# Will this change to a Trainium2 kernel pass its check?

The kernel runs 3 model parts in a row (gte, moonl, ernie) on the 8 cores of one Trainium2 chip. It is written with Tile and Bass and kept as a source tree under src/, which a build step joins into one file. The check builds it, runs it in the instruction-level simulator with the race detector on, and compares the outputs with a reference. The source before the change passes.

## The change

~~~diff
--- a/src/common/exchange.py
+++ b/src/common/exchange.py
@@ -8,4 +8,7 @@
     send(cc, sem, out, mine, "repeat", "R p f -> S p R f")
 def scatter(cc, sem, out, mine):
     send(cc, sem, out, mine, "rearrange", "R p S f -> S p R f")
+def credit(cc, sem):
+    told = cc.remote_sem_update_broadcast(cc.sems[sem])
+    cc.wait_inc(cc.sems[sem], told.ins.remote_sem_inc(), block_collective=True)
 
--- a/src/ernie/load.py
+++ b/src/ernie/load.py
@@ -44,7 +44,8 @@
             else:
                 nc.vector.wait_ge(s.pe[0], i + 1)
                 nc.vector.tensor_copy(p.kt[:, u, :], both[:, 0:1408]).then_inc(s.dve[0], 1)
-        done[(s.pe[0], n)] = whole(*(p.k[u] for u in seqs), c.ident, *a.pair[2:4])
+        done[(s.pe[0], n)] = whole(*(p.k[u] for u in seqs), c.ident, *a.pair[2 : 2 + min(2, n)])
         done[(s.dve[0], (n + 1) // 2)] = whole(p.kt, a.pair[2])
-        done[(s.act[0], n // 2)] = whole(p.kt, a.pair[3])
+        if n > 1:
+            done[(s.act[0], n // 2)] = whole(p.kt, a.pair[3])
 
--- a/src/ernie/mix.py
+++ b/src/ernie/mix.py
@@ -18,6 +18,7 @@
     parts, stat, done = p.z_all[:].rearrange("p (b g) (k i) -> p g b k i", g=2, k=8), a.bank(2)[:, 0:24], {}
     with tc.tile_critical(name="ernie_norm", done=done):
         clock.keep(nc, c, a.bank(3), 4)
+        nc.sync.wait_ge(s.dve[0], 1)
         nc.vector.tensor_tensor(p.z[:].rearrange("p k (b i) -> p b k i", b=4), parts[:, 0], parts[:, 1], OP.add).then_inc(s.dve[0], 1)
         nc.scalar.wait_ge(s.dve[0], 1)
         nc.scalar.activation(p.sq[:], p.z[:], ACT.Square).then_inc(s.act[0], 1)
--- a/src/gte/attend.py
+++ b/src/gte/attend.py
@@ -4,8 +4,8 @@
 from src.gte.config import SCALE, TILE_COL, TILE_ROWS
 from src.gte.project import GROUPS, angles, chunk
 OP, ACT, AX = mybir.AluOpType, mybir.ActivationFunctionType, mybir.AxisListType
-LATE_BANK = (6, 7, 6, 7, 6, 7)
-ORDER = "S0 S1 L0 S2 L1 T0 S3 L2 T1 S4 L3 T2 S5 L4 T3 L5 S6 M0 M1 M2 T4 S7 M3 T5 S8 M4 T6 M5 T7 M6 T8 M7 M8"
+LATE_BANK = (6, 7, 6, 4, 7, 6)
+ORDER = "L0 L1 S0 S1 L3 S2 T0 S3 L2 T1 S4 L4 T2 S5 L5 T3 S6 M0 M1 M2 T4 S7 M3 T5 S8 M4 T6 M5 T7 M6 T8 M7 M8"
 PARTS = ((0, 3, 6, slice(0, 320)), (1, 6, 7, slice(0, 320)), (2, 8, 6, slice(0, 256)), (2, 9, 7, slice(256, 320)))
 def tile_scores(nc, p, a, s, n):
     h, i = n // 3, n % 3
@@ -20,8 +20,8 @@
     last.then_inc(s.pe[0], 1)
 def late_projection(nc, c, p, a, s, n):
     bank = a.bank(LATE_BANK[n])
-    if n >= 2:
-        nc.tensor.wait_ge((s.dve[3], s.dve[3], s.dve[3], s.act[2])[n - 2], (2, 4, 6, 1)[n - 2])
+    if n in (2, 4, 5):
+        nc.tensor.wait_ge(s.dve[3], {2: 2, 4: 4, 5: 6}[n])
     if n < 3:
         chunk(nc, p, bank[:, 0:320], GROUPS[n][1], GROUPS[n][2], 1).then_inc(s.pe[3], 1)
         return
@@ -39,6 +39,8 @@
     rows, out, one = TILE_ROWS[i], turned_tile(a, n), dict(stop=True, skip_group_check=True)
     q = slice(TILE_COL[i], TILE_COL[i] + rows)
     nc.tensor.wait_ge(s.dve[1], n + 1)
+    if n == 0:
+        nc.tensor.wait_ge(s.act[2], 1)
     if n < 7:
         nc.tensor.wait_ge(s.act[0], n)
     for j in range(5):
@@ -103,13 +105,14 @@
     for k in range(1, 4):
         scaled(nc, p, a, s, k)
 def weights(nc, p, a, s):
+    values(nc, p, a, s, 0)
     for n in range(9):
         h, i = n // 3, n % 3
         nc.scalar.wait_ge(s.pe[1], n + 1)
         out = p.pt[h][:, :, TILE_COL[i] : TILE_COL[i] + TILE_ROWS[i]]
         nc.scalar.activation(out, turned_tile(a, n), ACT.Exp, scale=SCALE).then_inc(s.act[0], 1)
-        if n in (1, 2, 3):
-            values(nc, p, a, s, n - 1)
+        if n in (1, 2):
+            values(nc, p, a, s, n)
         for k in ((0,) if n == 4 else (1,) if n == 6 else (2, 3) if n == 8 else ()):
             h, tiles, bank, cols = PARTS[k]
             nc.scalar.wait_ge(s.pe[2], tiles)
@@ -138,7 +141,7 @@
         done[(s.pe[0], 9)] = whole(*p.qz, *p.kt, *a.pair[0:2])
         done[(s.pe[1], 9)] = whole(*p.qz, *p.kt, c.ones, *p.diag, *a.pair[0:3])
         done[(s.pe[2], 9)] = whole(p.va, *p.pt, a.pair[3])
-        done[(s.pe[3], 6)] = whole(p.wk, p.wq, p.wv, p.xt, p.xq, p.bv, a.pair[3])
+        done[(s.pe[3], 6)] = whole(p.wk, p.wq, p.wv, p.xt, p.xq, p.bv, *a.pair[2:4])
         done[(s.dve[0], 9)] = whole(p.negm, *a.pair[0:2])
         done[(s.dve[1], 9)] = whole(c.ident, p.negm, *p.diag)
         done[(s.dve[2], 2)] = whole(p.mix_send[0])
@@ -147,5 +150,5 @@
         done[(s.pool[0], 2)] = whole(p.kt[1], *p.t)
         done[(s.act[0], 9)] = whole(*p.pt, *a.pair[0:3])
         done[(s.act[1], 8)] = whole(*p.rec, a.pair[3])
-        done[(s.act[2], 3)] = whole(p.va, a.pair[3])
+        done[(s.act[2], 3)] = whole(p.va, *a.pair[2:4])
 
--- a/src/gte/project.py
+++ b/src/gte/project.py
@@ -1,6 +1,7 @@
 from concourse import mybir
 from src.common import stream
 from src.common.order import whole
+from src.gte.rows import half
 OP = mybir.AluOpType
 GROUPS = ((0, "k", slice(0, 320)), (2, "k", slice(320, 640)), (4, "q", slice(0, 320)))
 def chunk(nc, p, out, what, cols, m):
@@ -10,8 +11,21 @@
     return last
 def angles(p, what):
     return (p.bcol[:, 3:6], p.cst) if what == "k" else (p.bcol[:, 0:3], p.csq)
+def turn_angles(nc, c, p, a, s, pid):
+    for i in range(2):
+        bank = a.bank_bf(5 + i)[:, 0:640]
+        for t in range(5):
+            last = nc.tensor.transpose(bank[:, 128 * t : 128 * t + 128], p.cs4[:, i, t, :], c.ident[:])
+        last.then_inc(s.pe[2], 1)
+        out = p.cst[:, i : i + 1, :].rearrange("p o (s i) -> p o s i", i=80)
+        nc.scalar.wait_ge(s.pe[2], 1 + i)
+        nc.scalar.copy(out[:, 0, :, 64:80], bank[:, 0:128].rearrange("p (s i) -> p s i", i=16)).then_inc(s.act[0], 1)
+        nc.scalar.copy(out[:, 0, :, 0:64], bank[:, 128:640].rearrange("p (s i) -> p s i", i=64)).then_inc(s.act[0], 1)
+    nc.vector.wait_ge(s.act[0], 4)
+    nc.vector.tensor_copy(p.csq[:].rearrange("p k (s i) -> p k s i", i=40), half(p.cst[:], pid)).then_inc(s.dve[2], 1)
 def turns(nc, p, a, s):
     stt = nc.vector.scalar_tensor_tensor
+    nc.vector.wait_ge(s.dve[2], 2)
     for g, (first, what, cols) in enumerate(GROUPS):
         b, cs = angles(p, what)
         t = p.t[2 * (g % 2) : 2 * (g % 2) + 2]
@@ -34,8 +48,7 @@
     last.then_inc(s.pe[1], 1)
     nc.vector.wait_ge(s.pe[1], 1)
     nc.vector.tensor_copy(p.bcol[:], a.bank(7)[:, 0:6]).then_inc(s.dve[2], 1)
-    nc.vector.wait_ge(s.dve[2], 1)
-def run(tc, nc, c, p, a, s, loads):
+def run(tc, nc, c, p, a, s, pid, loads):
     done = {}
     with tc.tile_critical(name="gte_project", done=done):
         stream.issue(nc, s.load, loads)
@@ -43,15 +56,20 @@
         nc.gpsimd.memset(p.va[:, :, :, 64:128], 1.0).then_inc(s.pool[1], 1)
         for first, what, cols in GROUPS:
             for i, m in enumerate((0, 2)):
+                if first + i == 5:
+                    nc.tensor.wait_ge(s.act[0], 2)
                 chunk(nc, p, a.bank(first + i)[:, 0:320], what, cols, m).then_inc(s.pe[0], 1)
                 if first == i == 0:
                     biases(nc, c, p, a, s)
+                    turn_angles(nc, c, p, a, s, pid)
         turns(nc, p, a, s)
         done[(s.pe[0], 6)] = whole(p.wk, p.wq, p.xt, p.xq, *a.pair[0:3])
         done[(s.dve[0], 4)] = whole(*a.pair[0:2])
-        done[(s.dve[0], 6)] = whole(p.bcol, p.cst, p.csq, a.pair[2])
+        done[(s.dve[0], 6)] = whole(p.cst, p.csq, a.pair[2])
         done[(s.pe[1], 1)] = whole(p.brow, c.ones, a.pair[3])
-        done[(s.dve[2], 1)] = whole(p.bcol, a.pair[3])
+        done[(s.pe[2], 2)] = whole(p.cs4, c.ident, *a.pair[2:4])
+        done[(s.act[0], 4)] = whole(p.cst, *a.pair[2:4])
+        done[(s.dve[2], 2)] = whole(p.bcol, p.csq, a.pair[3])
         done[(s.dve[1], 1)] = whole(p.qz[0])
         done[(s.dve[1], 2)] = whole(p.qz[1], *p.t)
         done[(s.pool[0], 2)] = whole(p.kt[0], *p.t)
--- a/src/gte/rows.py
+++ b/src/gte/rows.py
@@ -12,6 +12,8 @@
 def own_order(t, ap):
     blocks = ap.rearrange("p k (s i) -> p k s i", i=80)
     return blocks[:, :, :, 64:80] if t == 0 else blocks[:, :, 2 * t - 2 : 2 * t, 0:64]
+def half(ap, pid):
+    return ap.rearrange("p k (s i) -> p k s i", i=80)[:, :, :, bass.ds(40 * (pid % 2), 40)]
 def split(t, ap):
     return ap.rearrange("p k (s i) -> p k s i", i=16 if t == 0 else 64)
 def swap_halves(engine, w):
@@ -37,16 +39,6 @@
         else:
             nc.vector.wait_ge(turned, t + 1)
             nc.vector.tensor_copy(out, src).then_inc(s.dve[0], 1)
-    nc.tensor.wait_ge(ready, 5)
-    for i in range(2):
-        bank = a.bank_bf(5 + i)[:, 0:640]
-        for t in range(5):
-            last = nc.tensor.transpose(bank[:, 128 * t : 128 * t + 128], p.cs4[:, i, t, :], c.ident[:])
-        last.then_inc(turned, 1)
-        out = p.cst[:, i : i + 1, :].rearrange("p o (s i) -> p o s i", i=80)
-        nc.scalar.wait_ge(turned, 6 + i)
-        nc.scalar.copy(out[:, 0, :, 64:80], bank[:, 0:128].rearrange("p (s i) -> p s i", i=16)).then_inc(s.act[0], 1)
-        nc.scalar.copy(out[:, 0, :, 0:64], bank[:, 128:640].rearrange("p (s i) -> p s i", i=64)).then_inc(s.act[0], 1)
 def spread_angles(nc, p, s):
     cos, sin = (p.cs4[:, i].rearrange("p t (h two e) -> p t h two e", two=2, e=32) for i in range(2))
     flat = p.cs4[:, 0].rearrange("p t (q e) -> p t q e", e=32)
@@ -71,11 +63,9 @@
     for half, t in ((slice(64, 128), p.qz[0]), (slice(0, 64), p.qz[1]), (slice(64, 128), p.qz[2]), (slice(64, 128), p.kt[1]), (slice(0, 128), p.negm)):
         nc.vector.memset(t[half, :], 0.0).then_inc(s.dve[2], 1)
 def pick(nc, p, s, pid):
-    nc.vector.wait_ge(s.act[0], 6)
+    nc.vector.wait_ge(s.act[0], 2)
     nc.vector.wait_ge(s.dve[0], 3)
-    half = lambda ap: ap.rearrange("p k (s i) -> p k s i", i=80)[:, :, :, bass.ds(40 * (pid % 2), 40)]
-    nc.vector.tensor_copy(p.xq[:].rearrange("p k (s i) -> p k s i", i=40), half(p.xt[:])).then_inc(s.dve[1], 1)
-    nc.vector.tensor_copy(p.csq[:].rearrange("p k (s i) -> p k s i", i=40), half(p.cst[:])).then_inc(s.dve[1], 1)
+    nc.vector.tensor_copy(p.xq[:].rearrange("p k (s i) -> p k s i", i=40), half(p.xt[:], pid)).then_inc(s.dve[1], 1)
 def run(tc, nc, c, p, a, s, ins, pid):
     todo, done = loads(p, ins), {}
     with tc.tile_critical(name="gte_rows", done=done):
@@ -95,12 +85,11 @@
         done[(s.angle[0], 16)] = done[(s.angle[1], 16)] = whole(p.cs)
         done[(s.pool[0], 5)] = whole(c.ones, c.ident, p.cs, p.cs4)
         done[(s.pool[1], 4)] = whole(p.wq)
-        done[(s.pe[0], 7)] = whole(p.rows, c.ident, p.cs4, c.ones, *a.pair)
+        done[(s.pe[0], 5)] = whole(p.rows, c.ident, c.ones, *a.pair)
         done[(s.act[0], 2)] = whole(p.xt, a.pair[1], a.pair[0])
-        done[(s.act[0], 6)] = whole(p.cst, *a.pair[2:4])
         done[(s.dve[0], 3)] = whole(p.xt, *a.pair[0:3])
         done[(s.dve[1], 4)] = whole(p.wk)
         done[(s.dve[1], 8)] = whole(p.brow)
-        done[(s.dve[1], 10)] = whole(p.xq, p.csq)
+        done[(s.dve[1], 9)] = whole(p.xq)
         done[(s.dve[2], 5)] = whole(*p.qz, p.kt[1], p.negm)
 
--- a/src/moonl/attend.py
+++ b/src/moonl/attend.py
@@ -66,10 +66,9 @@
         nc.scalar.activation(out, a.bank(3 + n % 3)[:, 0 : 128 * i + 128], ACT.Exp, scale=SCALE).then_inc(s.act[0], 1)
         if n in (4, 5):
             nc.scalar.wait_ge(s.pe[2], n - 1)
-            inverse(nc, s, p.rec[n - 4][:, 0, :], a.bank(n + 2)[64:128, 256:512], 2 * n - 7)
+            inverse(nc, s, p.rec[0][:, n - 4, :], a.bank(n + 2)[64:128, 256:512], 2 * n - 7)
     nc.scalar.wait_ge(s.pe[2], 8)
-    for h in range(2):
-        inverse(nc, s, p.rec[h][:, 1, :], a.bank(2)[64:128, 256 * h : 256 * h + 256], 2 * h + 5)
+    inverse(nc, s, p.rec[1][:].rearrange("p h q -> p (h q)"), a.bank(2)[64:128], 5)
 def inverse(nc, s, out, total, first):
     nc.scalar.activation(out, total, ACT.Ln).then_inc(s.act[1], 1)
     nc.scalar.wait_ge(s.act[1], first)
@@ -77,10 +76,10 @@
 def scaled(nc, p, a, s):
     for k in range(4):
         h, late = k % 2, k < 2
-        nc.vector.wait_ge(s.act[1], 2 * k + 2)
+        nc.vector.wait_ge(s.act[1], min(2 * k + 2, 6))
         out = p.mix_send[64 * h : 64 * h + 64].rearrange("p s i -> p (s i)")[:, 256 if late else 0 : 512 if late else 256]
         src = a.bank(6 + h)[0:64, 256:512] if late else a.bank(2)[0:64, 256 * h : 256 * h + 256]
-        nc.vector.tensor_tensor(out, src, p.rec[h][:, k // 2, :], OP.mult).then_inc(s.dve[2], 1)
+        nc.vector.tensor_tensor(out, src, p.rec[k // 2][:, h, :], OP.mult).then_inc(s.dve[2], 1)
 def run(tc, nc, c, p, a, s, loads):
     done = {}
     with tc.tile_critical(name="moonl_attend", done=done):
@@ -97,5 +96,5 @@
         done[(s.dve[1], 8)] = whole(c.ident, p.negm, *p.diag)
         done[(s.dve[2], 4)] = whole(p.mix_send, *p.rec, a.pair[1], a.pair[3])
         done[(s.act[0], 8)] = whole(*p.pt, *a.pair[1:3])
-        done[(s.act[1], 8)] = whole(*p.rec, a.pair[1], a.pair[3])
+        done[(s.act[1], 6)] = whole(*p.rec, a.pair[1], a.pair[3])
 
--- a/src/moonl/project.py
+++ b/src/moonl/project.py
@@ -4,7 +4,6 @@
 OP = mybir.AluOpType
 def matmuls(nc, c, p, a, s):
     h, lk = ([t[:].rearrange("p r (k i) -> p r k i", k=3) for t in ts] for ts in (p.h_all, [p.lk_all]))
-    clock.keep(nc, c, a.bank(0), 4)
     for piece in range(2):
         for m in (1, 0):
             for k in range(3 * piece, 3 * piece + 3):
@@ -19,6 +18,7 @@
         for k in range(2):
             last = nc.tensor.matmul(out, lk[0][:, r, k, :], p.lift4[:, k, 128:256], start=r < 2 and k == 0, stop=k == 1, skip_group_check=True)
     last.then_inc(s.pe[0], 1)
+    clock.keep(nc, c, a.bank(7), 8)
 def plain_parts(nc, p, a, s):
     for n, bank, out in ((2, 0, p.qt), (3, 2, p.kt)):
         nc.scalar.wait_ge(s.pe[0], n)
@@ -56,7 +56,8 @@
         matmuls(nc, c, p, a, s)
         plain_parts(nc, p, a, s)
         turned_parts(nc, p, a, s)
-        done[(s.pe[0], 4)] = whole(c.ones, p.wq4, *p.h_all, p.lift4, p.lk_all, *a.pair[0:2])
+        done[(s.pe[0], 4)] = whole(p.wq4, *p.h_all, p.lift4, p.lk_all, *a.pair[0:2])
+        done[(s.pe[0], 4)] += whole(c.ones, a.pair[3])
         done[(s.act[0], 5)] = whole(*p.qt, *p.kt, p.va, *a.pair[0:2])
         done[(s.dve[0], 6)] = whole(*p.qt, *p.kt, *p.t, p.cos, p.sin, p.lk_all, *a.pair[0:2])
 
--- a/src/schedule.py
+++ b/src/schedule.py
@@ -28,14 +28,14 @@
     c, g, m, e = consts.place(a), gte_plan.place(a), moonl_plan.place(a), ernie_plan.place(a)
     y0_dram, y1_dram = nc.dram_tensor("y0_gathered", [8, 80, 768], BF), nc.dram_tensor("y1_gathered", [8, 64, 1024], BF)
     landing = [t[:] for t in (*g.mix, *g.x1_all, *g.y_all, y0_dram, *m.h_all, m.lk_all, m.mix, *m.h2_all, *m.y_all, y1_dram, e.x_all, e.z_all, e.y_all)]
-    with tc.manual_schedule(), exchange.opened(tc, landing, 22) as cc:
+    with tc.manual_schedule(), exchange.opened(tc, landing, 24) as cc:
         program(tc, nc, ins, outs, cc, a, s, c, g, m, e, y0_dram, y1_dram)
 def program(tc, nc, ins, outs, cc, a, s, c, g, m, e, y0_dram, y1_dram):
     pid = nc.vector.partition_id()
     nc.scalar.preload_act_table_set("natural_log_exp_and_others")
     gte_rows.run(tc, nc, c, g, a, s, ins, pid)
     consts.masks(tc, nc, c, s)
-    gte_project.run(tc, nc, c, g, a, s, gte_mix.loads(g, ins) + gte_ffn.loads(g, ins))
+    gte_project.run(tc, nc, c, g, a, s, pid, gte_mix.loads(g, ins) + gte_ffn.loads(g, ins))
     moonl_ffn_loads = moonl_load.ffn_loads(m, ins)
     gte_attend.run(tc, nc, c, g, a, s, moonl_load.loads(m, ins) + ernie_load.angle_loads(e, ins) + consts.loads(c, ins) + moonl_ffn_loads[0:2])
     for i in range(2):
@@ -59,29 +59,32 @@
     exchange.gather(cc, 9, m.lk_all[:], m.lk[:].rearrange("p k i -> p (k i)"))
     gte_finish.rows(tc, nc, c, g, a, s)
     moonl_project.pads(tc, nc, m, s)
-    ernie_load.turn_keys(tc, nc, c, e, a, s, (0, 1))
-    moonl_project.run(tc, nc, c, m, a, s, values[0:2] + ernie_load.weight_loads(e, ins, "qkv"))
+    ernie_load.turn_keys(tc, nc, c, e, a, s, (0,))
+    moonl_project.run(tc, nc, c, m, a, s, values[0:1] + ernie_load.weight_loads(e, ins, "qkv"))
+    exchange.credit(cc, 22)
     exchange.send(cc, 10, y0_dram[:], g.y0_rows[:], "repeat", "R p f -> S R p f")
     moonl_attend.run(tc, nc, c, m, a, s, [])
     exchange.scatter(cc, 11, m.mix[:], m.mix_send[:])
-    ernie_load.turn_keys(tc, nc, c, e, a, s, (2, 3))
-    moonl_mix.run(tc, nc, c, m, a, s, g.y0, values[2:4] + ernie_load.weight_loads(e, ins, ("gate",)))
+    ernie_load.turn_keys(tc, nc, c, e, a, s, (1, 2))
+    moonl_mix.run(tc, nc, c, m, a, s, g.y0, values[1:3] + ernie_load.weight_loads(e, ins, ("gate",)))
     for q in range(2):
         exchange.scatter(cc, 12 + q, m.h2_all[q][:], m.h2_send[q][:])
-    ernie_load.turn_keys(tc, nc, c, e, a, s, (4, 5))
-    moonl_ffn.run(tc, nc, m, a, s, ernie_load.weight_loads(e, ins, "o") + values[4:6])
+    ernie_load.turn_keys(tc, nc, c, e, a, s, (3,))
+    moonl_ffn.run(tc, nc, m, a, s, ernie_load.weight_loads(e, ins, "o") + values[3:4])
     for q in range(4):
         exchange.scatter(cc, 14 + q, m.y_all[q][:], m.y_send[q][:])
     gte_finish.store(nc, y0_dram, outs[0])
+    ernie_load.turn_keys(tc, nc, c, e, a, s, (4, 5))
     moonl_finish.run(tc, nc, c, m, a, s, e.x_send)
     exchange.scatter(cc, 18, e.x_all[:], e.x_send[:])
     moonl_finish.rows(tc, nc, c, m, a, s)
-    ernie_enter.run(tc, nc, c, e, a, s, ernie_load.weight_loads(e, ins, ("up", "down")))
+    ernie_enter.run(tc, nc, c, e, a, s, values[4:6] + ernie_load.weight_loads(e, ins, ("up", "down")))
+    exchange.credit(cc, 23)
+    exchange.send(cc, 19, y1_dram[:], m.y1_rows[:], "repeat", "R p f -> S R p f")
     ernie_attend.run(tc, nc, c, e, a, s)
     ernie_mix.part(tc, nc, c, e, a, s)
     exchange.gather(cc, 20, e.z_all[:], e.z_part[:])
     ernie_mix.normed(tc, nc, c, e, a, s)
-    exchange.send(cc, 19, y1_dram[:], m.y1_rows[:], "repeat", "R p f -> S R p f")
     nc.sync.dma_start(out=outs[1][:].rearrange("(r p) f -> r p f", r=8), in_=y1_dram[:])
     ernie_ffn.run(tc, nc, e, a, s)
     exchange.gather(cc, 21, e.y_all[:], e.y_part[:])
~~~

## Review

No result has been printed yet. The change touches the send credits in src/common/exchange.py, the schedule order, the gte projection, gte attention, moonl projection and ernie key turning. How does src/schedule.py order the regions, sends and key turns?

~~~text
$ cat -n src/schedule.py | sed -n '1,80p'
1	from src.common import consts, exchange, sems
2	from src.common.arena import BF, Arena
3	from src.ernie import attend as ernie_attend
4	from src.ernie import enter as ernie_enter
5	from src.ernie import ffn as ernie_ffn
6	from src.ernie import finish as ernie_finish
7	from src.ernie import load as ernie_load
8	from src.ernie import mix as ernie_mix
9	from src.ernie import plan as ernie_plan
10	from src.gte import attend as gte_attend
11	from src.gte import ffn as gte_ffn
12	from src.gte import finish as gte_finish
13	from src.gte import mix as gte_mix
14	from src.gte import plan as gte_plan
15	from src.gte import project as gte_project
16	from src.gte import rows as gte_rows
17	from src.moonl import attend as moonl_attend
18	from src.moonl import enter as moonl_enter
19	from src.moonl import ffn as moonl_ffn
20	from src.moonl import finish as moonl_finish
21	from src.moonl import load as moonl_load
22	from src.moonl import mix as moonl_mix
23	from src.moonl import plan as moonl_plan
24	from src.moonl import project as moonl_project
25	def run(tc, ins, outs):
26	    nc = tc.nc
27	    a, s = Arena(nc), sems.alloc(tc)
28	    c, g, m, e = consts.place(a), gte_plan.place(a), moonl_plan.place(a), ernie_plan.place(a)
29	    y0_dram, y1_dram = nc.dram_tensor("y0_gathered", [8, 80, 768], BF), nc.dram_tensor("y1_gathered", [8, 64, 1024], BF)
30	    landing = [t[:] for t in (*g.mix, *g.x1_all, *g.y_all, y0_dram, *m.h_all, m.lk_all, m.mix, *m.h2_all, *m.y_all, y1_dram, e.x_all, e.z_all, e.y_all)]
31	    with tc.manual_schedule(), exchange.opened(tc, landing, 22) as cc:
32	        program(tc, nc, ins, outs, cc, a, s, c, g, m, e, y0_dram, y1_dram)
33	def program(tc, nc, ins, outs, cc, a, s, c, g, m, e, y0_dram, y1_dram):
34	    pid = nc.vector.partition_id()
35	    nc.scalar.preload_act_table_set("natural_log_exp_and_others")
36	    gte_rows.run(tc, nc, c, g, a, s, ins, pid)
37	    consts.masks(tc, nc, c, s)
38	    gte_project.run(tc, nc, c, g, a, s, gte_mix.loads(g, ins) + gte_ffn.loads(g, ins))
39	    moonl_ffn_loads = moonl_load.ffn_loads(m, ins)
40	    gte_attend.run(tc, nc, c, g, a, s, moonl_load.loads(m, ins) + ernie_load.angle_loads(e, ins) + consts.loads(c, ins) + moonl_ffn_loads[0:2])
41	    for i in range(2):
42	        exchange.scatter(cc, i, g.mix[i][:], g.mix_send[i][:])
43	    moonl_load.spread_angles(tc, nc, m, s)
44	    consts.vector_columns(tc, nc, c, a, s)
45	    moonl_load.turn_angles(tc, nc, c, m, a, s)
46	    keys, values = ernie_load.key_loads(e, ins), ernie_load.value_loads(e, ins)
47	    gte_mix.run(tc, nc, c, g, a, s, pid, keys[0:3])
48	    for q in range(2):
49	        exchange.scatter(cc, 2 + q, g.x1_all[q][:], g.x1_send[q][:])
50	    moonl_load.pack(tc, nc, c, m, s)
51	    ernie_load.build_turn(tc, nc, c, e, a, s)
52	    gte_ffn.run(tc, nc, c, g, a, s, moonl_load.mix_loads(m, ins) + keys[3:6])
53	    for q in range(3):
54	        exchange.scatter(cc, 4 + q, g.y_all[q][:], g.y_send[q][:])
55	    gte_finish.run(tc, nc, c, g, a, s, moonl_ffn_loads[2:4])
56	    moonl_enter.run(tc, nc, c, m, a, s, g.y0, pid)
57	    for q in range(2):
58	        exchange.gather(cc, 7 + q, m.h_all[q][:], m.h[q][:].rearrange("p k i -> p (k i)"))
59	    exchange.gather(cc, 9, m.lk_all[:], m.lk[:].rearrange("p k i -> p (k i)"))
60	    gte_finish.rows(tc, nc, c, g, a, s)
61	    moonl_project.pads(tc, nc, m, s)
62	    ernie_load.turn_keys(tc, nc, c, e, a, s, (0, 1))
63	    moonl_project.run(tc, nc, c, m, a, s, values[0:2] + ernie_load.weight_loads(e, ins, "qkv"))
64	    exchange.send(cc, 10, y0_dram[:], g.y0_rows[:], "repeat", "R p f -> S R p f")
65	    moonl_attend.run(tc, nc, c, m, a, s, [])
66	    exchange.scatter(cc, 11, m.mix[:], m.mix_send[:])
67	    ernie_load.turn_keys(tc, nc, c, e, a, s, (2, 3))
68	    moonl_mix.run(tc, nc, c, m, a, s, g.y0, values[2:4] + ernie_load.weight_loads(e, ins, ("gate",)))
69	    for q in range(2):
70	        exchange.scatter(cc, 12 + q, m.h2_all[q][:], m.h2_send[q][:])
71	    ernie_load.turn_keys(tc, nc, c, e, a, s, (4, 5))
72	    moonl_ffn.run(tc, nc, m, a, s, ernie_load.weight_loads(e, ins, "o") + values[4:6])
73	    for q in range(4):
74	        exchange.scatter(cc, 14 + q, m.y_all[q][:], m.y_send[q][:])
75	    gte_finish.store(nc, y0_dram, outs[0])
76	    moonl_finish.run(tc, nc, c, m, a, s, e.x_send)
77	    exchange.scatter(cc, 18, e.x_all[:], e.x_send[:])
78	    moonl_finish.rows(tc, nc, c, m, a, s)
79	    ernie_enter.run(tc, nc, c, e, a, s, ernie_load.weight_loads(e, ins, ("up", "down")))
80	    ernie_attend.run(tc, nc, c, e, a, s)
~~~

src/schedule.py puts send 10 after moonl_project at lines 63-64 and turns keys before moonl_project, moonl_mix and moonl_ffn. Hazard: cs4, cst, csq and the banks move to gte_project. How does src/gte/project.py, the region that takes the angle work over, order its banks 0 to 7, its bcol wait, its vector turns and its done counts?

~~~text
$ cat -n src/gte/project.py | sed -n '1,62p'
1	from concourse import mybir
2	from src.common import stream
3	from src.common.order import whole
4	OP = mybir.AluOpType
5	GROUPS = ((0, "k", slice(0, 320)), (2, "k", slice(320, 640)), (4, "q", slice(0, 320)))
6	def chunk(nc, p, out, what, cols, m):
7	    w, x = (p.wk, p.xt) if what == "k" else (p.wq, p.xq)
8	    for k in range(6):
9	        last = nc.tensor.matmul(out, w[:, k, 128 * m : 128 * m + 128], x[:, k, cols], start=k == 0, stop=k == 5)
10	    return last
11	def angles(p, what):
12	    return (p.bcol[:, 3:6], p.cst) if what == "k" else (p.bcol[:, 0:3], p.csq)
13	def turns(nc, p, a, s):
14	    stt = nc.vector.scalar_tensor_tensor
15	    for g, (first, what, cols) in enumerate(GROUPS):
16	        b, cs = angles(p, what)
17	        t = p.t[2 * (g % 2) : 2 * (g % 2) + 2]
18	        if g == 2:
19	            nc.vector.wait_ge(s.pool[0], 1)
20	        for i, col in enumerate((0, 2)):
21	            nc.vector.wait_ge(s.pe[0], 2 * g + i + 1)
22	            stt(t[i][:], a.bank(first + i)[:, 0:320], b[:, col : col + 1], cs[:, i, cols], OP.add, OP.mult).then_inc(s.dve[0], 1)
23	        if what == "k":
24	            nc.gpsimd.wait_ge(s.dve[0], 2 * g + 2)
25	            nc.gpsimd.tensor_tensor(p.kt[0][:, cols], t[0][:], t[1][:], OP.add).then_inc(s.pool[0], 1)
26	    nc.vector.wait_ge(s.dve[0], 6)
27	    for h in range(2):
28	        half = slice(64 * h, 64 * h + 64)
29	        nc.vector.tensor_tensor(p.qz[h][half, :], p.t[0][half, :], p.t[1][half, :], OP.add).then_inc(s.dve[1], 1)
30	def biases(nc, c, p, a, s):
31	    for m in range(6):
32	        row = p.brow[:, m // 3, 128 * (m % 3) : 128 * (m % 3) + 128]
33	        last = nc.tensor.matmul(a.bank(7)[:, m : m + 1], row, c.ones[0:1, 0:1], start=m == 0, stop=True, skip_group_check=True)
34	    last.then_inc(s.pe[1], 1)
35	    nc.vector.wait_ge(s.pe[1], 1)
36	    nc.vector.tensor_copy(p.bcol[:], a.bank(7)[:, 0:6]).then_inc(s.dve[2], 1)
37	    nc.vector.wait_ge(s.dve[2], 1)
38	def run(tc, nc, c, p, a, s, loads):
39	    done = {}
40	    with tc.tile_critical(name="gte_project", done=done):
41	        stream.issue(nc, s.load, loads)
42	        stream.list_done(done, s.load, loads)
43	        nc.gpsimd.memset(p.va[:, :, :, 64:128], 1.0).then_inc(s.pool[1], 1)
44	        for first, what, cols in GROUPS:
45	            for i, m in enumerate((0, 2)):
46	                chunk(nc, p, a.bank(first + i)[:, 0:320], what, cols, m).then_inc(s.pe[0], 1)
47	                if first == i == 0:
48	                    biases(nc, c, p, a, s)
49	        turns(nc, p, a, s)
50	        done[(s.pe[0], 6)] = whole(p.wk, p.wq, p.xt, p.xq, *a.pair[0:3])
51	        done[(s.dve[0], 4)] = whole(*a.pair[0:2])
52	        done[(s.dve[0], 6)] = whole(p.bcol, p.cst, p.csq, a.pair[2])
53	        done[(s.pe[1], 1)] = whole(p.brow, c.ones, a.pair[3])
54	        done[(s.dve[2], 1)] = whole(p.bcol, a.pair[3])
55	        done[(s.dve[1], 1)] = whole(p.qz[0])
56	        done[(s.dve[1], 2)] = whole(p.qz[1], *p.t)
57	        done[(s.pool[0], 2)] = whole(p.kt[0], *p.t)
58	        done[(s.pool[1], 1)] = whole(p.va)
~~~

In gte_project the chunk into bank 5 gets wait act[0] of 2 and turns gets wait dve[2] of 2. Hazard: cs4, cst and csq may share bytes with t, kt, qz or loads in gte_project. How does src/gte/plan.py place them?

~~~text
$ cat -n src/gte/plan.py | sed -n '1,80p'
1	from types import SimpleNamespace
2	from src.common.arena import BF, F32
3	def place(a):
4	    p = SimpleNamespace()
5	    p.wq = a.at("w0", 0, "gte_wq", [128, 6, 384])
6	    p.wk = a.at("w0", 4608, "gte_wk", [128, 6, 384])
7	    p.wv = a.at("w0", 9216, "gte_wv", [128, 6, 192])
8	    p.wo_a = a.at("w0", 11520, "gte_wo_a", [128, 4, 768])
9	    p.wo_b = a.at("w0", 17664, "gte_wo_b", [64, 4, 768])
10	    p.gate = a.at("w0", 23808, "gte_gate", [128, 6, 768])
11	    p.up = a.at("w0", 33024, "gte_up", [128, 6, 768])
12	    p.down = a.at("w0", 42240, "gte_down", [128, 6, 768])
13	    p.rows = a.at("kv", 0, "gte_rows", [128, 5, 768])
14	    p.cs = a.at("kv", 7680, "gte_cs", [128, 2, 5, 32])
15	    p.cs4 = a.at("kv", 8320, "gte_cs4", [128, 2, 5, 128])
16	    p.xt = a.at("kv", 10880, "gte_xt", [128, 6, 640])
17	    p.xq = a.at("kv", 18560, "gte_xq", [128, 6, 320])
18	    p.cst = a.at("kv", 22400, "gte_cst", [128, 2, 640])
19	    p.csq = a.at("kv", 24960, "gte_csq", [128, 2, 320])
20	    p.kt = [a.at("kv", 26240 + 1280 * i, f"gte_kt{i}", [128, 640]) for i in range(2)]
21	    p.va = a.at("kv", 28800, "gte_va", [128, 5, 3, 128])
22	    p.brow = a.at("kv", 32640, "gte_brow", [1, 2, 384])
23	    p.bv = a.at("kv", 34176, "gte_bv", [1, 192])
24	    p.bcol = a.at("kv", 34560, "gte_bcol", [128, 6], F32)
25	    p.xown = a.at("kv", 34592, "gte_xown", [128, 6, 80])
26	    p.pt = [a.at("act", 3200 * i, f"gte_pt{i}", [128, 5, 320]) for i in range(3)]
27	    p.rec = [a.at("act", 9600 + 1280 * h, f"gte_rec{h}", [64, 320], F32) for h in range(3)]
28	    p.diag = [a.at("act", 13440 + 640 * i, f"gte_diag{i}", [128, 320]) for i in range(3)]
29	    p.negm = a.at("act", 15360, "gte_negm", [128, 16], F32)
30	    p.qz = [a.at("act", 15424 + 640 * h, f"gte_qz{h}", [128, 320]) for h in range(3)]
31	    p.mix_send = [a.at("act", 17344, "gte_mix_send0", [128, 8, 40]), a.at("act", 17984, "gte_mix_send1", [64, 8, 40])]
32	    p.t = [a.at("act", 18624 + 1280 * i, f"gte_t{i}", [128, 320], F32) for i in range(4)]
33	    p.mix = [a.at("rx", 17408, "gte_mix0", [128, 8, 40]), a.at("rx", 18048, "gte_mix1", [64, 8, 40])]
34	    p.zb = a.at("act", 23744, "gte_zb", [128, 6, 80])
35	    p.c = a.at("act", 24704, "gte_c", [128, 6, 80], F32)
36	    p.sq = a.at("act", 26624, "gte_sq", [128, 6, 80])
37	    p.r = a.at("act", 27584, "gte_r", [128, 80], F32)
38	    p.n = a.at("act", 27904, "gte_n", [128, 6, 80], F32)
39	    p.x1 = a.at("act", 29824, "gte_x1", [128, 6, 80])
40	    p.x1_send = [a.at("act", 30784 + 1920 * q, f"gte_x1_send{q}", [128, 8, 120]) for q in range(2)]
41	    p.y0 = a.at("act", 34624, "gte_y0", [128, 6, 80])
42	    p.y0_rows = a.at("act", 35584, "gte_y0_rows", [80, 768])
43	    p.x1_all = [a.at("rx", 1920 * q, f"gte_x1_all{q}", [128, 8, 120]) for q in range(2)]
44	    p.act = [a.at("act", 1280 * i, f"gte_act{i}", [128, 320], F32) for i in range(2)]
45	    p.hid = a.at("act", 2560, "gte_hid", [128, 6, 320])
46	    p.y_send = [a.at("act", 6400 + 1280 * q, f"gte_y_send{q}", [128, 8, 80]) for q in range(3)]
47	    p.y_all = [a.at("rx", 4096 + 1280 * q, f"gte_y_all{q}", [128, 8, 80]) for q in range(3)]
48	    return p
~~~

The placement needs the region starts: how do src/common/arena.py regions, offsets and pairs map to bytes, and can tensors of different regions share them?

~~~text
$ cat -n src/common/arena.py | sed -n '1,40p'
1	from concourse import mybir
2	BF, F32 = mybir.dt.bfloat16, mybir.dt.float32
3	REGIONS = {
4	    "const": (0, 4096),
5	    "w0": (4096, 55296),
6	    "w1": (59392, 51456),
7	    "kv": (110848, 35584),
8	    "rx": (146432, 18688),
9	    "act": (165120, 46592),
10	}
11	SIZE = 211712
12	class Arena:
13	    def __init__(self, nc):
14	        slab = nc.alloc_sbuf_tensor("arena", [128, SIZE], mybir.dt.uint8)
15	        self.nc, self.base = nc, nc.lookup_mloc(slab).addr
16	        self.pair = [nc.alloc_psum_tensor(f"pair{i}", [128, 1024], F32) for i in range(4)]
17	    def at(self, region, offset, name, shape, dtype=BF):
18	        start, size = REGIONS[region]
19	        bytes_ = mybir.dt.size(dtype)
20	        for n in shape[1:]:
21	            bytes_ *= n
22	        assert offset % 32 == 0 and offset + bytes_ <= size, (region, name, offset, bytes_)
23	        return self.nc.alloc_sbuf_tensor_at(name, shape, dtype, offset=self.base + start + offset)
24	    def bank(self, i):
25	        return self.pair[i // 2][:, 512 * (i % 2) : 512 * (i % 2) + 512]
26	    def bank_bf(self, i):
27	        return self.bank(i).bitcast(BF)
~~~

The gte plan gives cs4 8320-10880, cst 22400-24960 and csq from 24960 in kv, apart from kt, va, brow, bcol and the act tiles of gte_project. How does src/ernie/load.py turn keys, choose banks, and place loads?

~~~text
$ cat -n src/ernie/load.py | sed -n '1,55p'
1	from concourse import mybir
2	from src.common import stream
3	from src.common.order import whole
4	OP = mybir.AluOpType
5	def angle_loads(p, ins):
6	    return [(p.cs, p.cs[i : i + 1, :], ins["ernie_" + n][:]) for i, n in enumerate(("cos", "sin"))]
7	def key_loads(p, ins):
8	    return [(p.k[u], p.k[u][:], ins["ernie_k_past"][u, 0].rearrange("(p j) e -> p j e", p=128)) for u in range(6)]
9	def value_loads(p, ins):
10	    return [(p.v, p.v[:, u], ins["ernie_v_past"][u, 0].rearrange("(p j) e -> p j e", p=128)) for u in range(6)]
11	def weight_loads(p, ins, names):
12	    by_name = dict(q=p.wq, k=p.wk, v=p.wv, o=p.wo, gate=p.gate, up=p.up, down=p.down)
13	    return [stream.whole_weight(by_name[n], ins["ernie_w_" + n]) for n in names]
14	def build_turn(tc, nc, c, p, a, s):
15	    bank, done = a.bank_bf(7), {}
16	    with tc.tile_critical(name="ernie_turn", done=done):
17	        pairs = p.cs2[:].rearrange("p (i two) -> p i two", two=2)
18	        for side in range(2):
19	            last = nc.vector.tensor_copy(pairs[:, :, side], p.cs[:])
20	        last.then_inc(s.dve[0], 1)
21	        nc.tensor.wait_ge(s.dve[0], 1)
22	        nc.tensor.transpose(bank[:, 0:2], p.cs2[:], c.ident[0:2, 0:2]).then_inc(s.pe[0], 1)
23	        nc.vector.wait_ge(s.pe[0], 1)
24	        nc.vector.tensor_copy(p.cols[:], bank[:, 0:2]).then_inc(s.dve[0], 1)
25	        nc.vector.wait_ge(s.dve[0], 2)
26	        nc.vector.tensor_scalar(p.turn_a[:], c.swap_signed[:], p.cols[:, 1:2], None, OP.mult).then_inc(s.dve[0], 1)
27	        nc.vector.wait_ge(s.dve[0], 3)
28	        nc.vector.scalar_tensor_tensor(c.turn[:], c.ident[:], p.cols[:, 0:1], p.turn_a[:], OP.mult, OP.add).then_inc(s.dve[0], 1)
29	        done[(s.pe[0], 1)] = whole(p.cs2, c.ident, a.pair[3])
30	        done[(s.dve[0], 4)] = whole(p.cs, p.cs2, p.cols, p.turn_a, c.swap_signed, c.ident, c.turn, a.pair[3])
31	def turn_keys(tc, nc, c, p, a, s, seqs):
32	    done, n = {}, len(seqs)
33	    with tc.tile_critical(name="ernie_keys", done=done):
34	        for i, u in enumerate(seqs):
35	            both = a.pair[2 + i % 2][:].bitcast(p.kt.dtype)
36	            if i >= 2:
37	                nc.tensor.wait_ge((s.dve[0], s.act[0])[i % 2], i // 2)
38	            for j in range(11):
39	                last = nc.tensor.transpose(both[:, 128 * j : 128 * j + 128], p.k[u][:, j, :], c.ident[:])
40	            last.then_inc(s.pe[0], 1)
41	            if i % 2:
42	                nc.scalar.wait_ge(s.pe[0], i + 1)
43	                nc.scalar.copy(p.kt[:, u, :], both[:, 0:1408]).then_inc(s.act[0], 1)
44	            else:
45	                nc.vector.wait_ge(s.pe[0], i + 1)
46	                nc.vector.tensor_copy(p.kt[:, u, :], both[:, 0:1408]).then_inc(s.dve[0], 1)
47	        done[(s.pe[0], n)] = whole(*(p.k[u] for u in seqs), c.ident, *a.pair[2:4])
48	        done[(s.dve[0], (n + 1) // 2)] = whole(p.kt, a.pair[2])
49	        done[(s.act[0], n // 2)] = whole(p.kt, a.pair[3])
~~~

The tiles of the ernie plan decide which bytes k, kt and v share. Which at lines place them?

~~~text
$ grep -rnE 'a\.at\(' src/ernie/plan.py
5:    p.wq = a.at("w0", 16384, "ernie_wq", [128, 8, 1024])
6:    p.wk = a.at("w0", 32768, "ernie_wk", [128, 8, 128])
7:    p.wv = a.at("w0", 34816, "ernie_wv", [128, 8, 128])
8:    p.wo = a.at("w1", 0, "ernie_wo", [128, 8, 1024])
9:    p.gate = a.at("w0", 36864, "ernie_gate", [128, 8, 384])
10:    p.up = a.at("w0", 43008, "ernie_up", [128, 8, 384])
11:    p.down = a.at("w0", 49152, "ernie_down", [128, 3, 1024])
12:    p.v = a.at("kv", 0, "ernie_v", [128, 6, 11, 128])
13:    p.kt = a.at("kv", 16896, "ernie_kt", [128, 6, 1408])
14:    p.k = [a.at("kv", 2816 * u, f"ernie_k{u}", [128, 11, 128]) for u in range(6)]
15:    p.x_send = a.at("act", 28416, "ernie_x_send", [128, 8, 48])
16:    p.x_all = a.at("rx", 8192, "ernie_x_all", [128, 8, 48])
17:    p.sq = a.at("act", 29184, "ernie_sq", [128, 8, 24])
18:    p.r = a.at("act", 29568, "ernie_r", [128, 24], F32)
19:    p.xg = a.at("act", 29664, "ernie_xg", [128, 8, 6], F32)
20:    p.h = a.at("act", 29856, "ernie_h", [128, 8, 6])
21:    p.qk = a.at("act", 29952, "ernie_qk", [128, 54])
22:    p.qkr = a.at("act", 30080, "ernie_qkr", [128, 54])
23:    p.vn = a.at("act", 30208, "ernie_vn", [128, 6], F32)
24:    p.top = a.at("act", 30240, "ernie_top", [128, 48])
25:    p.top2 = a.at("act", 30336, "ernie_top2", [128, 48])
26:    p.negm = a.at("act", 30432, "ernie_negm", [48, 1], F32)
27:    p.diag = a.at("act", 30464, "ernie_diag", [48, 48])
28:    p.pt = a.at("act", 30560, "ernie_pt", [128, 6, 11, 8])
29:    p.pn, p.tot, p.rec, p.o, p.o2 = (a.at("act", 31616 + 192 * i, f"ernie_{n}", [128, 48], F32) for i, n in enumerate(("pn", "tot", "rec", "o", "o2")))
30:    p.mix = a.at("act", 32576, "ernie_mix", [128, 48])
31:    p.z_part = a.at("act", 32672, "ernie_z_part", [128, 48], F32)
32:    p.z_all = a.at("rx", 8960, "ernie_z_all", [128, 8, 48], F32)
33:    p.z = a.at("act", 32864, "ernie_z", [128, 8, 24], F32)
34:    p.zg = a.at("act", 33632, "ernie_zg", [128, 8, 24], F32)
35:    p.h2 = a.at("act", 34400, "ernie_h2", [128, 8, 24])
36:    p.act = a.at("act", 34784, "ernie_act", [128, 72], F32)
37:    p.hid = a.at("act", 35072, "ernie_hid", [128, 3, 24])
38:    p.y_part = a.at("act", 35232, "ernie_y_part", [128, 192])
39:    p.y_all = a.at("rx", 10496, "ernie_y_all", [128, 8, 192])
40:    p.y2 = a.at("act", 35616, "ernie_y2", [128, 8, 24])
41:    p.y2_rows = a.at("act", 36096, "ernie_y2_rows", [24, 1024])
42:    p.cs = a.at("const", 2720, "ernie_cs", [2, 64])
43:    p.cs2 = a.at("const", 2848, "ernie_cs2", [2, 128])
44:    p.cols = a.at("const", 3104, "ernie_cols", [128, 2], F32)
(41 lines in all)
~~~

Keys lie at kv 2816*u under v[:, u], so value loads must follow their turns; the new schedule pairs them so. Hazard: clock.keep into bank 7 now follows the last pe[0] increment of moonl_project. How does src/moonl/attend.py touch banks 6 to 7, and in which PE order?

~~~text
$ cat -n src/moonl/attend.py | sed -n '1,80p'
1	from concourse import mybir
2	from src.common import stream
3	from src.common.order import whole
4	from src.moonl.config import SCALE
5	OP, ACT, AX = mybir.AluOpType, mybir.ActivationFunctionType, mybir.AxisListType
6	START = (1152, 896, 512, 0)
7	ORDER = "S0 S1 S2 T0 S3 T1 S4 T2 M0 S5 T3 M1 S6 T4 M2 S7 T5 M3 T6 M4 T7 M5 M6 M7"
8	def tile(n):
9	    return n % 2, 3 - n // 2
10	def tile_scores(nc, c, p, a, s, n):
11	    h, i = tile(n)
12	    out, q = a.bank(n % 3), slice(128 * i, 128 * i + 128)
13	    if n >= 3:
14	        nc.tensor.wait_ge(s.dve[0], n - 2)
15	    nc.tensor.matmul(out[:, 0 : 128 * i + 128], p.qt[h][:, q], p.kt[h][:, 0 : 128 * i + 128], start=True, stop=False)
16	    nc.tensor.matmul(out[:, q], c.ident[:], c.mask[:], start=False, stop=True).then_inc(s.pe[0], 1)
17	def turned_scores(nc, c, p, a, s, n):
18	    h, i = tile(n)
19	    out, one = a.bank(3 + n % 3)[:, 0 : 128 * i + 128].rearrange("p (j q) -> p j q", q=128), dict(stop=True, skip_group_check=True)
20	    q = slice(128 * i, 128 * i + 128)
21	    nc.tensor.wait_ge(s.dve[1], n + 1)
22	    if n >= 3:
23	        nc.tensor.wait_ge(s.act[0], n - 2)
24	    for j in range(i + 1):
25	        nc.tensor.matmul(out[:, j], p.kt[h][:, 128 * j : 128 * j + 128], p.qt[h][:, q], start=j == 0, **one)
26	    nc.tensor.matmul(out[:, i], c.ident[:], c.mask_t[:], start=False, **one)
27	    shift = p.diag[h][:, q].unsqueeze(1).broadcast_to([128, i + 1, 128])
28	    nc.tensor.matmul(out, c.ones[:], shift, start=False, **one).then_inc(s.pe[1], 1)
29	def mixed(a, n):
30	    h, i = tile(n)
31	    at = 128 * (i % 2) + (256 if i >= 2 else 256 * h)
32	    return a.bank(6 + h if i >= 2 else 2)[:, at : at + 128]
33	def mix(nc, p, a, s, n):
34	    h, i = tile(n)
35	    nc.tensor.wait_ge(s.act[0], n + 1)
36	    if n == 4:
37	        nc.tensor.wait_ge(s.dve[0], 6)
38	    for j in range(i + 1):
39	        src = p.pt[h][:, START[i] + 128 * j : START[i] + 128 * j + 128]
40	        last = nc.tensor.matmul(mixed(a, n), p.va[:, j, h, :], src, start=j == 0, stop=True, skip_group_check=True)
41	    last.then_inc(s.pe[2], 1)
42	def matmuls(nc, c, p, a, s):
43	    for step in ORDER.split():
44	        n = int(step[1])
45	        if step[0] == "S":
46	            tile_scores(nc, c, p, a, s, n)
47	        elif step[0] == "T":
48	            turned_scores(nc, c, p, a, s, n)
49	        else:
50	            mix(nc, p, a, s, n)
51	def maxima(nc, c, p, a, s):
52	    for n in range(9):
53	        if n < 8:
54	            nc.vector.wait_ge(s.pe[0], n + 1)
55	            src = a.bank(n % 3)[:, 0 : 128 * tile(n)[1] + 128]
56	            nc.vector.tensor_reduce(p.negm[:, n : n + 1], src, AX.X, OP.max, negate=True).then_inc(s.dve[0], 1)
57	        if n >= 1:
58	            h, i = tile(n - 1)
59	            nc.vector.wait_ge(s.dve[0], n)
60	            nc.vector.tensor_scalar(p.diag[h][:, 128 * i : 128 * i + 128], c.ident[:], p.negm[:, n - 1 : n], None, OP.mult).then_inc(s.dve[1], 1)
61	def weights(nc, p, a, s):
62	    for n in range(8):
63	        h, i = tile(n)
64	        nc.scalar.wait_ge(s.pe[1], n + 1)
65	        out = p.pt[h][:, START[i] : START[i] + 128 * i + 128]
66	        nc.scalar.activation(out, a.bank(3 + n % 3)[:, 0 : 128 * i + 128], ACT.Exp, scale=SCALE).then_inc(s.act[0], 1)
67	        if n in (4, 5):
68	            nc.scalar.wait_ge(s.pe[2], n - 1)
69	            inverse(nc, s, p.rec[n - 4][:, 0, :], a.bank(n + 2)[64:128, 256:512], 2 * n - 7)
70	    nc.scalar.wait_ge(s.pe[2], 8)
71	    for h in range(2):
72	        inverse(nc, s, p.rec[h][:, 1, :], a.bank(2)[64:128, 256 * h : 256 * h + 256], 2 * h + 5)
73	def inverse(nc, s, out, total, first):
74	    nc.scalar.activation(out, total, ACT.Ln).then_inc(s.act[1], 1)
75	    nc.scalar.wait_ge(s.act[1], first)
76	    nc.scalar.activation(out, out, ACT.Exp, scale=-1.0).then_inc(s.act[1], 1)
77	def scaled(nc, p, a, s):
78	    for k in range(4):
79	        h, late = k % 2, k < 2
80	        nc.vector.wait_ge(s.act[1], 2 * k + 2)
~~~

In moonl_attend PE writes bank 7 in its mix steps, and Activation reads it at line 69 behind a wait for pe[2]. The late projections of gte_attend take new banks 4, 6 and 7 and a new PE order. How do src/gte/attend.py's scores, transposes and late projections share banks 4 to 7 and their counts?

~~~text
$ cat -n src/gte/attend.py | sed -n '1,80p'
1	from concourse import mybir
2	from src.common import stream
3	from src.common.order import whole
4	from src.gte.config import SCALE, TILE_COL, TILE_ROWS
5	from src.gte.project import GROUPS, angles, chunk
6	OP, ACT, AX = mybir.AluOpType, mybir.ActivationFunctionType, mybir.AxisListType
7	LATE_BANK = (6, 7, 6, 7, 6, 7)
8	ORDER = "S0 S1 L0 S2 L1 T0 S3 L2 T1 S4 L3 T2 S5 L4 T3 L5 S6 M0 M1 M2 T4 S7 M3 T5 S8 M4 T6 M5 T7 M6 T8 M7 M8"
9	PARTS = ((0, 3, 6, slice(0, 320)), (1, 6, 7, slice(0, 320)), (2, 8, 6, slice(0, 256)), (2, 9, 7, slice(256, 320)))
10	def tile_scores(nc, p, a, s, n):
11	    h, i = n // 3, n % 3
12	    rows, col, out = TILE_ROWS[i], TILE_COL[i], a.pair[n % 2]
13	    if n >= 2:
14	        nc.tensor.wait_ge(s.dve[0], n - 1)
15	    if n == 6:
16	        nc.tensor.wait_ge(s.dve[3], 7)
17	        nc.tensor.wait_ge(s.pool[0], 2)
18	    for lo, hi in ((0, 512), (512, 640)):
19	        last = nc.tensor.matmul(out[0:rows, lo:hi], p.qz[h][:, col : col + rows], p.kt[h // 2][:, lo:hi], start=True, stop=True)
20	    last.then_inc(s.pe[0], 1)
21	def late_projection(nc, c, p, a, s, n):
22	    bank = a.bank(LATE_BANK[n])
23	    if n >= 2:
24	        nc.tensor.wait_ge((s.dve[3], s.dve[3], s.dve[3], s.act[2])[n - 2], (2, 4, 6, 1)[n - 2])
25	    if n < 3:
26	        chunk(nc, p, bank[:, 0:320], GROUPS[n][1], GROUPS[n][2], 1).then_inc(s.pe[3], 1)
27	        return
28	    for j in range(2 * (n - 3), min(5, 2 * (n - 3) + 2)):
29	        out = bank[:, 256 * (j % 2) : 256 * (j % 2) + 192]
30	        for k in range(6):
31	            nc.tensor.matmul(out, p.xt[:, k, 128 * j : 128 * j + 128], p.wv[:, k, :], start=k == j % 2 == 0, stop=False, skip_group_check=True)
32	        last = nc.tensor.matmul(out, c.ones[0:1, :], p.bv[:], start=False, stop=True, skip_group_check=True)
33	    last.then_inc(s.pe[3], 1)
34	def turned_tile(a, n):
35	    rows = TILE_ROWS[n % 3]
36	    return a.pair[(2, 1, 0)[max(0, n - 6)]][:, 0 : 5 * rows].rearrange("p (j q) -> p j q", j=5)
37	def turned_scores(nc, c, p, a, s, n):
38	    h, i = n // 3, n % 3
39	    rows, out, one = TILE_ROWS[i], turned_tile(a, n), dict(stop=True, skip_group_check=True)
40	    q = slice(TILE_COL[i], TILE_COL[i] + rows)
41	    nc.tensor.wait_ge(s.dve[1], n + 1)
42	    if n < 7:
43	        nc.tensor.wait_ge(s.act[0], n)
44	    for j in range(5):
45	        nc.tensor.matmul(out[:, j], p.kt[h // 2][:, 128 * j : 128 * j + 128], p.qz[h][:, q], start=j * rows in (0, 512), **one)
46	    for blocks in ((slice(0, 4), slice(4, 5)) if rows == 128 else (slice(0, 5),)):
47	        shift = p.diag[h][:, q].unsqueeze(1).broadcast_to([128, blocks.stop - blocks.start, rows])
48	        last = nc.tensor.matmul(out[:, blocks], c.ones[:], shift, start=False, **one)
49	    last.then_inc(s.pe[1], 1)
50	def mix(nc, p, a, s, n):
51	    h, i = n // 3, n % 3
52	    q = slice(TILE_COL[i], TILE_COL[i] + TILE_ROWS[i])
53	    if n == 0:
54	        nc.tensor.wait_ge(s.act[2], 3)
55	    if n in (6, 8):
56	        nc.tensor.wait_ge(s.dve[2], n // 2 - 2)
57	    nc.tensor.wait_ge(s.act[0], n + 1)
58	    for j in range(5):
59	        last = nc.tensor.matmul(a.bank(7 if n == 8 else 6 + h % 2)[:, q], p.va[:, j, h, :], p.pt[h][:, j, q], start=j == 0, stop=True, skip_group_check=True)
60	    last.then_inc(s.pe[2], 1)
61	def matmuls(nc, c, p, a, s):
62	    for step in ORDER.split():
63	        n = int(step[1])
64	        if step[0] == "S":
65	            tile_scores(nc, p, a, s, n)
66	        elif step[0] == "L":
67	            late_projection(nc, c, p, a, s, n)
68	        elif step[0] == "T":
69	            turned_scores(nc, c, p, a, s, n)
70	        else:
71	            mix(nc, p, a, s, n)
72	def late_turn(nc, p, a, s, g):
73	    stt = nc.vector.scalar_tensor_tensor
74	    _, what, cols = GROUPS[g]
75	    (b, cs), third = angles(p, what), a.bank(LATE_BANK[g])[:, 0:320]
76	    t = p.t[2 * (g % 2) : 2 * (g % 2) + 2]
77	    nc.vector.wait_ge(s.pe[3], g + 1)
78	    if g == 2:
79	        nc.vector.wait_ge(s.pool[0], 1)
80	    stt(t[0][0:64, :], third[0:64], b[0:64, 1:2], cs[0:64, 0, cols], OP.add, OP.mult).then_inc(s.dve[3], 1)
~~~

Which engine order do weights, late sums and run give in the rest of the file?

~~~text
$ cat -n src/gte/attend.py | sed -n '80,155p'
80	    stt(t[0][0:64, :], third[0:64], b[0:64, 1:2], cs[0:64, 0, cols], OP.add, OP.mult).then_inc(s.dve[3], 1)
81	    stt(t[1][0:64, :], third[64:128], b[64:128, 1:2], cs[64:128, 1, cols], OP.add, OP.mult).then_inc(s.dve[3], 1)
82	    if what == "k":
83	        nc.gpsimd.wait_ge(s.dve[3], 2 * g + 2)
84	        nc.gpsimd.tensor_tensor(p.kt[1][0:64, cols], t[0][0:64, :], t[1][0:64, :], OP.add).then_inc(s.pool[0], 1)
85	    else:
86	        nc.vector.wait_ge(s.dve[3], 6)
87	        nc.vector.tensor_tensor(p.qz[2][0:64, :], t[0][0:64, :], t[1][0:64, :], OP.add).then_inc(s.dve[3], 1)
88	def maxima(nc, c, p, a, s):
89	    for n in range(10):
90	        if n < 9:
91	            rows = TILE_ROWS[n % 3]
92	            nc.vector.wait_ge(s.pe[0], n + 1)
93	            nc.vector.tensor_reduce(p.negm[0:rows, n : n + 1], a.pair[n % 2][0:rows, 0:640], AX.X, OP.max, negate=True).then_inc(s.dve[0], 1)
94	        if n >= 1:
95	            h, i = (n - 1) // 3, (n - 1) % 3
96	            nc.vector.wait_ge(s.dve[0], n)
97	            out = p.diag[h][:, TILE_COL[i] : TILE_COL[i] + TILE_ROWS[i]]
98	            nc.vector.tensor_scalar(out, c.ident[:, 0 : TILE_ROWS[i]], p.negm[:, n - 1 : n], None, OP.mult).then_inc(s.dve[1], 1)
99	        if 1 <= n <= 3:
100	            late_turn(nc, p, a, s, n - 1)
101	        if n == 8:
102	            scaled(nc, p, a, s, 0)
103	    for k in range(1, 4):
104	        scaled(nc, p, a, s, k)
105	def weights(nc, p, a, s):
106	    for n in range(9):
107	        h, i = n // 3, n % 3
108	        nc.scalar.wait_ge(s.pe[1], n + 1)
109	        out = p.pt[h][:, :, TILE_COL[i] : TILE_COL[i] + TILE_ROWS[i]]
110	        nc.scalar.activation(out, turned_tile(a, n), ACT.Exp, scale=SCALE).then_inc(s.act[0], 1)
111	        if n in (1, 2, 3):
112	            values(nc, p, a, s, n - 1)
113	        for k in ((0,) if n == 4 else (1,) if n == 6 else (2, 3) if n == 8 else ()):
114	            h, tiles, bank, cols = PARTS[k]
115	            nc.scalar.wait_ge(s.pe[2], tiles)
116	            nc.scalar.activation(p.rec[h][:, cols], a.bank(bank)[64:128, cols], ACT.Ln).then_inc(s.act[1], 1)
117	            nc.scalar.wait_ge(s.act[1], 2 * k + 1)
118	            nc.scalar.activation(p.rec[h][:, cols], p.rec[h][:, cols], ACT.Exp, scale=-1.0).then_inc(s.act[1], 1)
119	def values(nc, p, a, s, n):
120	    j = 2 * n
121	    tiles = min(2, 5 - j)
122	    nc.scalar.wait_ge(s.pe[3], n + 4)
123	    src = a.bank(LATE_BANK[n + 3])[:, 0 : 256 * tiles].rearrange("p (j n) -> p j n", j=tiles)[:, :, 0:192].rearrange("p j (h e) -> p j h e", h=3)
124	    nc.scalar.copy(p.va[:, j : j + tiles, :, 0:64], src).then_inc(s.act[2], 1)
125	def scaled(nc, p, a, s, k):
126	    h, _, bank, cols = PARTS[k]
127	    nc.vector.wait_ge(s.act[1], 2 * k + 2)
128	    out = p.mix_send[h // 2][64 * (h % 2) : 64 * (h % 2) + 64].rearrange("p s i -> p (s i)")
129	    nc.vector.tensor_tensor(out[:, cols], a.bank(bank)[0:64, cols], p.rec[h][:, cols], OP.mult).then_inc(s.dve[2], 1)
130	def run(tc, nc, c, p, a, s, loads):
131	    done = {}
132	    with tc.tile_critical(name="gte_attend", done=done):
133	        stream.issue(nc, s.load, loads)
134	        stream.list_done(done, s.load, loads)
135	        matmuls(nc, c, p, a, s)
136	        maxima(nc, c, p, a, s)
137	        weights(nc, p, a, s)
138	        done[(s.pe[0], 9)] = whole(*p.qz, *p.kt, *a.pair[0:2])
139	        done[(s.pe[1], 9)] = whole(*p.qz, *p.kt, c.ones, *p.diag, *a.pair[0:3])
140	        done[(s.pe[2], 9)] = whole(p.va, *p.pt, a.pair[3])
141	        done[(s.pe[3], 6)] = whole(p.wk, p.wq, p.wv, p.xt, p.xq, p.bv, a.pair[3])
142	        done[(s.dve[0], 9)] = whole(p.negm, *a.pair[0:2])
143	        done[(s.dve[1], 9)] = whole(c.ident, p.negm, *p.diag)
144	        done[(s.dve[2], 2)] = whole(p.mix_send[0])
145	        done[(s.dve[2], 4)] = whole(p.mix_send[1], *p.rec, a.pair[3])
146	        done[(s.dve[3], 7)] = whole(p.bcol, p.cst, p.csq, *p.t, p.qz[2], a.pair[3])
147	        done[(s.pool[0], 2)] = whole(p.kt[1], *p.t)
148	        done[(s.act[0], 9)] = whole(*p.pt, *a.pair[0:3])
149	        done[(s.act[1], 8)] = whole(*p.rec, a.pair[3])
150	        done[(s.act[2], 3)] = whole(p.va, a.pair[3])
~~~

In gte_attend, values(0) waits pe[3] of 4, yet the new order puts L0, L1, L3 before T0 and L2 after it, while T0 waits act[2] of 1. Who else increments pe[3] or act[2] in src?

~~~text
$ grep -rnE 's\.(pe\[3\]|act\[2\])' src
src/gte/attend.py:24:        nc.tensor.wait_ge((s.dve[3], s.dve[3], s.dve[3], s.act[2])[n - 2], (2, 4, 6, 1)[n - 2])
src/gte/attend.py:26:        chunk(nc, p, bank[:, 0:320], GROUPS[n][1], GROUPS[n][2], 1).then_inc(s.pe[3], 1)
src/gte/attend.py:33:    last.then_inc(s.pe[3], 1)
src/gte/attend.py:54:        nc.tensor.wait_ge(s.act[2], 3)
src/gte/attend.py:77:    nc.vector.wait_ge(s.pe[3], g + 1)
src/gte/attend.py:122:    nc.scalar.wait_ge(s.pe[3], n + 4)
src/gte/attend.py:124:    nc.scalar.copy(p.va[:, j : j + tiles, :, 0:64], src).then_inc(s.act[2], 1)
src/gte/attend.py:141:        done[(s.pe[3], 6)] = whole(p.wk, p.wq, p.wv, p.xt, p.xq, p.bv, a.pair[3])
src/gte/attend.py:150:        done[(s.act[2], 3)] = whole(p.va, a.pair[3])
~~~

The whole-tree grep shows pe[3] raised in lines 26 and 33 and act[2] in line 124 of gte/attend.py alone. Hazard still open: the keep in moonl_project sits behind the last pe[0] increment. What do the matmuls, plain parts and done counts there list for banks and PE order?

~~~text
$ cat -n src/moonl/project.py | sed -n '1,64p'
1	from concourse import mybir
2	from src.common import clock, stream
3	from src.common.order import whole
4	OP = mybir.AluOpType
5	def matmuls(nc, c, p, a, s):
6	    h, lk = ([t[:].rearrange("p r (k i) -> p r k i", k=3) for t in ts] for ts in (p.h_all, [p.lk_all]))
7	    clock.keep(nc, c, a.bank(0), 4)
8	    for piece in range(2):
9	        for m in (1, 0):
10	            for k in range(3 * piece, 3 * piece + 3):
11	                last = nc.tensor.matmul(a.bank(m), p.wq4[:, k, 128 * m : 128 * m + 128], h[piece][:, :, k % 3, :], start=k == 0, stop=k == 5)
12	            if piece:
13	                last.then_inc(s.pe[0], 1)
14	    for k in range(2):
15	        last = nc.tensor.matmul(a.bank(2), p.lift4[:, k, 0:128], lk[0][:, :, k, :], start=k == 0, stop=k == 1)
16	    last.then_inc(s.pe[0], 1)
17	    for r in range(8):
18	        out = a.bank(3)[64 * (r % 2) : 64 * (r % 2) + 64, 128 * (r // 2) : 128 * (r // 2) + 128]
19	        for k in range(2):
20	            last = nc.tensor.matmul(out, lk[0][:, r, k, :], p.lift4[:, k, 128:256], start=r < 2 and k == 0, stop=k == 1, skip_group_check=True)
21	    last.then_inc(s.pe[0], 1)
22	def plain_parts(nc, p, a, s):
23	    for n, bank, out in ((2, 0, p.qt), (3, 2, p.kt)):
24	        nc.scalar.wait_ge(s.pe[0], n)
25	        for head in range(2):
26	            nc.scalar.copy(out[head][0:64, :], a.bank(bank)[64 * head : 64 * head + 64]).then_inc(s.act[0], 1)
27	    nc.scalar.wait_ge(s.pe[0], 4)
28	    nc.scalar.copy(p.va[:, :, :, 0:64], a.bank(3).rearrange("p (j h e) -> p j h e", j=4, h=2)).then_inc(s.act[0], 1)
29	def turned_parts(nc, p, a, s):
30	    nc.vector.wait_ge(s.pe[0], 1)
31	    nc.vector.tensor_tensor(p.t[0][:], a.bank(1)[0:64], p.cos[0:64, :], OP.mult).then_inc(s.dve[0], 1)
32	    nc.vector.tensor_tensor(p.t[1][:], a.bank(1)[64:128], p.sin[64:128, :], OP.mult).then_inc(s.dve[0], 1)
33	    nc.vector.wait_ge(s.dve[0], 2)
34	    for head in range(2):
35	        half = slice(32 * head, 32 * head + 32)
36	        nc.vector.tensor_tensor(p.qt[head][64:96, :], p.t[0][half, :], p.t[1][half, :], OP.add).then_inc(s.dve[0], 1)
37	    for head in range(2):
38	        src = p.lk_all[0:32].rearrange("p r (k i) -> p r k i", k=3)[:, :, 2, :]
39	        nc.vector.tensor_copy(p.kt[head][64:96, :].rearrange("p (r i) -> p r i", r=8), src).then_inc(s.dve[0], 1)
40	def pads(tc, nc, p, s):
41	    done = {}
42	    with tc.tile_critical(name="moonl_pads", done=done):
43	        for t in (*p.qt, *p.kt):
44	            last = nc.vector.memset(t[96:128, :], 0.0)
45	        last.then_inc(s.dve[0], 1)
46	        nc.gpsimd.memset(p.va[:, :, :, 64:128], 1.0).then_inc(s.pool[0], 1)
47	        done[(s.dve[0], 1)] = whole(*p.qt, *p.kt)
48	        done[(s.pool[0], 1)] = whole(p.va)
49	def run(tc, nc, c, p, a, s, loads):
50	    done = {}
51	    with tc.tile_critical(name="moonl_project", done=done):
52	        nc.sync.wait_ge(s.pe[0], 3)
53	        stream.issue(nc, s.load, loads)
54	        stream.list_done(done, s.load, loads)
55	        nc.gpsimd.wait_ge(s.pe[0], 3)
56	        matmuls(nc, c, p, a, s)
57	        plain_parts(nc, p, a, s)
58	        turned_parts(nc, p, a, s)
59	        done[(s.pe[0], 4)] = whole(c.ones, p.wq4, *p.h_all, p.lift4, p.lk_all, *a.pair[0:2])
60	        done[(s.act[0], 5)] = whole(*p.qt, *p.kt, p.va, *a.pair[0:2])
61	        done[(s.dve[0], 6)] = whole(*p.qt, *p.kt, *p.t, p.cos, p.sin, p.lk_all, *a.pair[0:2])
~~~

The cycle in gte_attend rests on read lines. Does the check stop on that cycle of waits?

## Verdict

1. The change gives gte_attend the PE order L0 L1 S0 S1 L3 S2 T0 S3 L2, makes T0 wait for act[2] of 1, and makes values(0) Activation's first step in weights.
2. Before, L0, L1 and L2 raised pe[3] to 3 and L3 raised it to 4, so values(n) at line 122 waits for n + 4, and late_turn(g) at line 77 waits for g + 1. Both waits are unchanged.
3. Now L0, L1 and L3 give pe[3] = 3 before T0 (lines 26 and 33 are its increments in src). values(0) waits for 4, which L2 gives, behind T0 on PE. T0 waits for act[2], raised at line 124 behind that wait. PE and Activation wait on each other for ever.
4. Behind it lies a race: late_turn(2) waits for pe[3] of 3, which L3 meets, while L2 still writes bank 6.
5. Closed: in gte_project cs4, cst and csq have own bytes in gte/plan.py, bank 5 waits for act[0] of 2, and turns waits for dve[2] of 2. Each value load follows its key turn. The bank 7 keep precedes moonl's mix on PE.
6. Open: the order that the credits give, the tenants of y1_rows and whether 24 semaphores fit were not checked. The cycle weighs most.

Forecast: deadlock.

## The check

~~~text
tile_stack_gte_moonl_ernie.py: 35 modules, 1656 lines
E   concourse.bass_interp.DeadlockException: Deadlock detected!
Core 5 deadlocked waiting for Sem104 (pe3), sem=3 is_ge 4 in I-3955
Core 5 deadlocked waiting for Sem107 (act2), sem=0 is_ge 1 in I-606
Core 5 deadlocked waiting for Sem101 (pe0), sem=14 is_ge 15 in I-809
Core 5 deadlocked waiting for Sem111 (dve2), sem=7 is_ge 9 in I-3962
Core 5 deadlocked waiting for Sem102 (pe1), sem=1 is_ge 11 in I-4029
(cores stuck: [0, 1, 2, 3, 4, 5, 6, 7]; every core's waits and its program are in check.log)
1 failed
~~~

## Finding the cause

The output answers that the run stops with pe3 at 3 against a wait for 4 and act2 at 0 against 1, on core 5. The new order raises pe[3] by L0, L1, L3, L2, L4, L5, so both waits need those positions. Does the kernel pass with these counts?

The new ORDER line of src/gte/attend.py runs L0, L1 and L3 before T0 and L2 behind it, so pe[3] stands at 3 when PE reaches T0. The changed weights starts with values(0), whose unchanged wait of n + 4 asks for 4, which L2 gives. T0 waits for act[2] of 1, which values(0) raises after its own wait: a cycle between PE and Activation. The same shift leaves late_turn(2) with a wait for 3, which L3 meets before L2 has written bank 6. The positions in the new order are L0 1, L1 2, L3 3, L2 4, L4 5 and L5 6.

~~~diff
--- a/src/gte/attend.py
+++ b/src/gte/attend.py
@@ -76,7 +76,7 @@
     _, what, cols = GROUPS[g]
     (b, cs), third = angles(p, what), a.bank(LATE_BANK[g])[:, 0:320]
     t = p.t[2 * (g % 2) : 2 * (g % 2) + 2]
-    nc.vector.wait_ge(s.pe[3], g + 1)
+    nc.vector.wait_ge(s.pe[3], (1, 2, 4)[g])
     if g == 2:
         nc.vector.wait_ge(s.pool[0], 1)
     stt(t[0][0:64, :], third[0:64], b[0:64, 1:2], cs[0:64, 0, cols], OP.add, OP.mult).then_inc(s.dve[3], 1)
@@ -122,7 +122,7 @@
 def values(nc, p, a, s, n):
     j = 2 * n
     tiles = min(2, 5 - j)
-    nc.scalar.wait_ge(s.pe[3], n + 4)
+    nc.scalar.wait_ge(s.pe[3], (3, 5, 6)[n])
     src = a.bank(LATE_BANK[n + 3])[:, 0 : 256 * tiles].rearrange("p (j n) -> p j n", j=tiles)[:, :, 0:192].rearrange("p j (h e) -> p j h e", h=3)
     nc.scalar.copy(p.va[:, j : j + tiles, :, 0:64], src).then_inc(s.act[2], 1)
 def scaled(nc, p, a, s, k):
~~~

The deadlock should be gone: values(0) waits for 3, which L3 gives before T0, and late_turn(2) waits for 4, which L2 gives. The check likely passes, unless an untested part of the change, such as the credits, hides another fault.

~~~text
tile_stack_gte_moonl_ernie.py: 35 modules, 1656 lines
Relative error of output 0 in the simulator: 3.588e-03
Relative error of output 1 in the simulator: 6.526e-03
Relative error of output 2 in the simulator: 8.407e-03
1 passed
~~~

The fix was run again with one part left out at a time (lines of the changed kernel):
- src/gte/attend.py:79: needed; without it: E   concourse.bass_interp.WorkerRaceCondition: Worker process crashed during simulation: 1 (exit code 1), 2 (exit code 1), 3 (exit code 1), 4 (exit code 1), 5 (exit code 1), 6 (exit code 1), 7 (exit c
- src/gte/attend.py:125: needed; without it: E   concourse.bass_interp.DeadlockException: Deadlock detected!

## Why

In src/gte/attend.py the new ORDER runs L0, L1 and L3 before T0 and L2 after it, so pe[3] stands at 3 when PE reaches T0. There PE waits for act[2] of 1, which values(0) raises only after its unchanged wait for pe[3] of 4. The failing run reports these two waits, pe3 at 3 and act2 at 0. The same shift lets L3 meet late_turn(2)'s wait for 3 before L2 fills bank 6. With both counts corrected the check passed; restoring the old wait in values alone brought a deadlock, in late_turn alone a WorkerRaceCondition whose printed text names no accesses. In both versions that passed, each pe[3] wait in late_turn and values equalled its projection's position among the L steps of ORDER; in the change as first run, late_turn(2) and values(0) did not.

Read before the verdict: src/schedule.py:1-80, src/gte/project.py:1-62, src/gte/plan.py:1-80, src/common/arena.py:1-40, src/ernie/load.py:1-55, src/moonl/attend.py:1-80, src/gte/attend.py:1-80, src/gte/attend.py:80-155, src/moonl/project.py:1-64.
